# Will this change to a Trainium2 kernel pass its check?

The kernel runs 3 model parts in a row (aimv2, helium, llama1b) on the 8 cores of one Trainium2 chip. It is written with Tile and Bass and kept as a source tree under src/, which a build step joins into one file. The check builds it, runs it in the instruction-level simulator with the race detector on, and compares the outputs with a reference. The source before the change passes.

## The change

~~~diff
--- a/src/common/arena.py
+++ b/src/common/arena.py
@@ -20,12 +20,12 @@
     rows=(0, 1, 2, 3), q=4, k=5, v=6, table=7,
     scores=(0, 1, 2, 3), weights=(4, 7), mix=(5, 6), project=(7, 1, 2, 3),
     gate=(4, 4, 6, 4), up=(5, 5, 7, 5), hidden=(0, 1), down=((6, 7), (2, 3), (2, 3), (2, 3)),
-    fold=(2, 6, 2, 0), out=(2, 3, 0, 3),
+    fold=(2, 6, 2, 0), out=(2, 3, 3, 3),
 )
 HELIUM = SimpleNamespace(
     norm=(1, 0), raw=(6, 6, 4), swapped=(7, 7, 5), scores=((6, 7), (6, 7), (4, 5)), weights=(0, 1), project=(2, 6, 7),
 )
-LLAMA1B = SimpleNamespace(chain=3, qkv=2, past=2, values=2, keys=(2, 3, 4, 5))
+LLAMA1B = SimpleNamespace(chain=3, qkv=2, past=2, values=2, keys=(6, 7, 4, 5))
 class Arena:
     def __init__(self, nc, stack):
         self.nc = nc
--- a/src/helium/loads.py
+++ b/src/helium/loads.py
@@ -13,8 +13,7 @@
     k.stream.load("load_angles", loads)
 def load_front(k, b, after):
     low, high = rows(k, b, 0), rows(k, b, 1)
-    k.stream.load("load_helium", low[:1] + high, after=after)
-    k.stream.load("load_helium_kv", low[1:], queue="scalar", after=after)
+    k.stream.load("load_helium", [low[0], low[1], high[0], low[2], high[1], high[2]], after=after)
 def load_back(k, b, after):
     src = k.ins["helium_w_o"][:, :].rearrange("(k p) c -> p k c", p=P)
     k.stream.load("load_helium_o", pieces(b.wo, b.wo[:], src, 8), after=after)
--- a/src/llama1b/plan.py
+++ b/src/llama1b/plan.py
@@ -4,8 +4,8 @@
 from src.llama1b.config import HEAD, HEADS, KT, OUT, PAIRS, PAST, QUARTERS, ROWS, SEQS, TILES
 CACHE = {
     **per(2, "kc", [P, SEQS // 2, TILES, HEAD], BF16),
+    "keysT": ([P, PAIRS, PAST], BF16),
     "vc": ([P, SEQS, TILES, HEAD], BF16),
-    "keysT": ([P, PAIRS, PAST], BF16),
 }
 FRONT_A = {"wq": ([P, KT, HEADS * HEAD], BF16)}
 FRONT_B = {"wkv": ([P, CORES, 2, 2, HEAD], BF16)}
--- a/src/schedule.py
+++ b/src/schedule.py
@@ -96,23 +96,21 @@
         (turn, a, 3), (rotate, b, 0), (own, a, b, 0), (warm, 4, 3),
         (scores, b, 0, 0), (scores, b, 0, 1), (fold, a, 2), (send_z, a, 2), (warm, 4, 3), (divide, b, 0, 0), (weights, b, 0, 0, dve), (warm, 4, 1),
         (divide, b, 0, 1), (weights, b, 0, 1, dve), (warm, 4, 1), *mix(0),
-        (down, a, 3, dve, act), (send_down, a, 3), (a_up.squares, a, 0, act), (up, a, 0, 0), (a_fold.rows, a, 1),
-        (sq, a, b, 1, dve), (products, a, b, 1, 0), (sums, b, 1), (roots, b, 1), (products, a, b, 1, 1), (rounded, b, 1), (values, b, 1),
-        (a_up.sums, a, 0), (a_up.roots, a, 0),
+        (down, a, 3, dve, act), (send_down, a, 3), (a_up.squares, a, 0, act), (up, a, 0, 0), keys[0], (a_up.sums, a, 0), (a_up.roots, a, 0),
+        (up, a, 0, 1), (a_up.activate, a, 0), keys[1], (a_fold.rows, a, 1), (turn, a, 0), (warm, 3, 1),
         (h_project.run, b, 0), (l_loads.load_front, c, [b.mixR[0]]), (l_loads.load_cache, c, "k", [1], [b.mixR[0]]),
-        (swap, b, 1), (l_enter.pick, b, c), (l_enter.send, c), (table, b, 1), (rotate, b, 1), (own, a, b, 1),
-        (scores, b, 1, 0), (scores, b, 1, 1), keys[0], (fold, a, 3), (send_z, a, 3), keys[1], (up, a, 0, 1), (a_fold.rows, a, 2),
-        (l_enter.gain, c), (l_loads.load_cache, c, "v", [0, 1], [c.xR]), (l_loads.load_back, c, [c.xR]),
-        (divide, b, 1, 0), (divide, b, 1, 1), (l_qkv.products, c, 0), (l_enter.sums, c), (l_enter.roots, c), (a_up.activate, a, 0),
-        (l_qkv.tables, c), (l_qkv.scale_tables, c), (l_qkv.products, c, 1),
-        (l_qkv.rotate, c), (weights, b, 1, 0, act), (weights, b, 1, 1, act), keys[2], keys[3],
-        (l_scores.spread, c), *mix(1), (turn, a, 0), (a_fold.rows, a, 3), (outputs.send_first, a, b), (l_scores.scores, c), (sq, a, b, 2, dve),
+        (sq, a, b, 1, dve), (l_enter.pick, b, c), (l_enter.send, c), (products, a, b, 1, 0), (sums, b, 1), (roots, b, 1), (products, a, b, 1, 1),
+        (rounded, b, 1), (values, b, 1), (fold, a, 3), (send_z, a, 3), (swap, b, 1), (table, b, 1), keys[2], (a_fold.rows, a, 2),
+        (l_enter.gain, c), (l_loads.load_cache, c, "v", [0, 1], [c.xR]), (l_loads.load_back, c, [c.xR]), (rotate, b, 1), (own, a, b, 1),
+        (l_qkv.products, c, 0), (l_enter.sums, c), (l_enter.roots, c), (l_qkv.tables, c), (l_qkv.scale_tables, c), (l_qkv.products, c, 1),
+        (l_qkv.rotate, c), keys[3], (scores, b, 1, 0), (scores, b, 1, 1),
+        (l_scores.spread, c), (a_fold.rows, a, 3), (outputs.send_first, a, b), (warm, 2, 2), (l_scores.scores, c), (sq, a, b, 2, dve),
         (l_scores.exponents, c), (products, a, b, 2, 0), (sums, b, 2), (roots, b, 2), (products, a, b, 2, 1), (l_scores.divide, c), (rounded, b, 2),
         (l_mix.turn, c), (table, b, 2), (swap, b, 2), (values, b, 2),
-        (l_mix.values, c), (rotate, b, 2), (own, a, b, 2), (warm, 6, 2), (l_mix.lift, c), (l_mix.send, c),
-        (scores, b, 2, 0), (scores, b, 2, 1), (down, a, 0, dve, act), (send_down, a, 0), (divide, b, 2, 0), (divide, b, 2, 1),
-        (weights, b, 2, 0, dve), (weights, b, 2, 1, act), *mix(2), (outputs.store_first, a, b), (l_project.run, b, c), (h_project.run, b, 1), (fold, a, 0),
-        (a_fold.rows, a, 0), (warm, 3, 2), (h_project.run, b, 2),
+        (l_mix.values, c), (rotate, b, 2), (own, a, b, 2), (divide, b, 1, 0), (divide, b, 1, 1), (warm, 6, 2), (l_mix.lift, c), (l_mix.send, c),
+        (scores, b, 2, 0), (scores, b, 2, 1), (weights, b, 1, 0, dve), (weights, b, 1, 1, act), *mix(1), (divide, b, 2, 0), (divide, b, 2, 1),
+        (down, a, 0, dve, act), (send_down, a, 0), (weights, b, 2, 0, dve), (weights, b, 2, 1, act), *mix(2), (outputs.store_first, a, b),
+        (l_project.run, b, c), (h_project.run, b, 1), (fold, a, 0), (a_fold.rows, a, 0), (warm, 3, 2), (h_project.run, b, 2),
         (outputs.send_last, a, b, c), (outputs.store_last, a, b, c),
     ]
 
~~~

## Review

The change reorders steps of all three parts in the helium list of schedule.py, moves the PSUM banks of out and keys, merges the helium loads into one queue and swaps the order of keysT and vc. Which files does the source tree hold?

~~~text
$ wc -l src/*
    1 src/NAME
   30 src/aimv2/attention.py
   12 src/aimv2/config.py
   25 src/aimv2/fold.py
   27 src/aimv2/loads.py
   23 src/aimv2/mlp_down.py
   66 src/aimv2/mlp_up.py
   54 src/aimv2/norm.py
   71 src/aimv2/plan.py
   18 src/aimv2/project.py
   62 src/aimv2/qkv.py
  206 src/build.py
   50 src/common/arena.py
   47 src/common/attention.py
   52 src/common/consts.py
   28 src/common/core.py
   48 src/common/exchange.py
   39 src/common/gains.py
   54 src/common/lanes.py
   15 src/common/matmul.py
   33 src/common/norms.py
   24 src/common/places.py
   21 src/common/play.py
    9 src/common/softmax.py
   27 src/common/stream.py
   11 src/common/types.py
    7 src/common/warm.py
   37 src/helium/attention.py
   12 src/helium/config.py
   20 src/helium/loads.py
   27 src/helium/norm.py
   47 src/helium/plan.py
   20 src/helium/project.py
   60 src/helium/qkv.py
   43 src/helium/weights.py
   22 src/llama1b/cache.py
   12 src/llama1b/config.py
   31 src/llama1b/enter.py
   21 src/llama1b/loads.py
   58 src/llama1b/mix.py
   55 src/llama1b/plan.py
   13 src/llama1b/project.py
   44 src/llama1b/qkv.py
   65 src/llama1b/scores.py
   14 src/main.py
   22 src/outputs.py
  117 src/schedule.py
 1800 total
~~~

The file list shows schedule.py of 117 lines, which holds the step order. What order of steps does the whole schedule give before the change, and how are keys and mix built there?

~~~text
$ cat -n src/schedule.py | sed -n '40,117p'
40	            play(k, "aimv2", aimv2(k, a, b, c))
41	            play(k, "helium", helium(k, a, b, c))
42	def enter(k, a, b, c):
43	    dve = k.dve
44	    turn, copy, squares = a_norm.turn, a_norm.copy, a_norm.squares
45	    return [
46	        (a_loads.load_entry, a),
47	        (consts.first,), CUT,
48	        (a_loads.load_index,), (a_loads.load_mlp, a), (h_loads.load_angles, b),
49	        (warm, 7, 4), (turn, a, 0), (copy, a, 0, dve), (squares, a, 0), (warm, 7, 3), CUT,
50	        (gains.turn, 7, 1), CUT,
51	        (turn, a, 1), (copy, a, 1, dve), (squares, a, 1), (turn, a, 2), (copy, a, 2, dve), (squares, a, 2),
52	        (turn, a, 3), (copy, a, 3, dve), (squares, a, 3), (warm, 7, 1), (a_norm.roots, a), (l_loads.load_cache, c, "k", [0], []),
53	        (a_loads.load_own, a),
54	        (consts.rest,), (h_weights.constants, b), CUT,
55	    ]
56	def aimv2(k, a, b, c):
57	    act, dve = k.act, k.dve
58	    scores, exponents, weights, copy, mix, send_mix = a_att.scores, a_att.exponents, a_att.weights, a_att.copy, a_att.mix, a_att.send
59	    project, send_x1 = a_project.run, a_project.send
60	    gain = lambda lane, w, tiles: (a_up.gains, a, lane, w, tiles)
61	    scale = lambda lane, half, tiles: (h_weights.scale, b, lane, half, tiles)
62	    sq, up, sums, roots = a_up.squares, a_up.products, a_up.sums, a_up.roots
63	    activate, turn, down, send_down = a_up.activate, a_up.turn, a_down.run, a_down.send
64	    queries, keys, values = a_qkv.copy_queries, a_qkv.copy_keys, a_qkv.copy_values
65	    return [
66	        (a_qkv.gains_qk, a), (a_qkv.gains_v, a), (a_norm.diagonals, a), (a_qkv.products_qk, a),
67	        (a_qkv.products_v, a, range(6)), (queries, a, 1, 1), (keys, a), (queries, a, 2, 2),
68	        (scores, a, 1), (a_qkv.products_v, a, (6, 7)), (scores, a, 2), (scores, a, 3), (exponents, a, 1), (values, a),
69	        (queries, a, 0, 1), (scores, a, 0), (exponents, a, 2),
70	        (warm, 4, 2), (weights, a, 1), (exponents, a, 3), (warm, 5, 2), (copy, a, 1, dve), (mix, a, 1), (send_mix, a, 1),
71	        (weights, a, 2), (warm, 6, 1), (copy, a, 2, act), (exponents, a, 0), (mix, a, 2), (send_mix, a, 2),
72	        (weights, a, 3), (warm, 5, 2), (copy, a, 3, dve), (mix, a, 3), (send_mix, a, 3),
73	        (gains.turn, 4, 2), (weights, a, 0), (warm, 6, 1), (copy, a, 0, act), (warm, 4, 3),
74	        (project, a, 1), (send_x1, a, 1), gain(dve, a.wg, range(3)), (mix, a, 0),
75	        (project, a, 2), (send_x1, a, 2), (send_mix, a, 0), gain(dve, a.wg, range(3, 8)), gain(act, a.wu, range(2)),
76	        (project, a, 3), (send_x1, a, 3), gain(dve, a.wu, range(4, 8)), gain(act, a.wu, range(2, 4)), (warm, 4, 6),
77	        (sq, a, 1, dve), (h_loads.load_front, b, [a.x1R[1]]),
78	        (up, a, 1, 0), (sums, a, 1), (roots, a, 1), (up, a, 1, 1), (activate, a, 1),
79	        (up, a, 2, 0), (sq, a, 2, dve), (turn, a, 1), (h_weights.twice, b), (sums, a, 2), (roots, a, 2), (warm, 2, 1),
80	        (down, a, 1, dve, act), (send_down, a, 1),
81	        (up, a, 2, 1), scale(dve, 0, range(5)), (activate, a, 2), (sq, a, 3, act), (up, a, 3, 0), scale(dve, 0, (5, 6, 7)),
82	        (sums, a, 3), (roots, a, 3), (turn, a, 2), scale(act, 1, (0,)), (project, a, 0), scale(dve, 1, (5, 6, 7)), (warm, 2, 3),
83	        (a_fold.run, a, 1), (a_fold.send, a, 1), (send_x1, a, 0), scale(act, 1, (1, 2, 3)), (down, a, 2, act, act), (send_down, a, 2), scale(act, 1, (4,)),
84	        (h_weights.add_up, b, (0, 1, 2, 3, 5, 6, 7, 4)), (up, a, 3, 1), (h_weights.angles, b, (7, 6)), (activate, a, 3), (warm, 7, 1),
85	    ]
86	def helium(k, a, b, c):
87	    act, dve = k.act, k.dve
88	    scores, divide, weights, keys = h_att.scores, h_att.divide, h_att.weights, l_cache.steps(k, c)
89	    up, turn, down, send_down, fold, send_z = a_up.products, a_up.turn, a_down.run, a_down.send, a_fold.run, a_fold.send
90	    sq, products, sums, roots, rounded = h_norm.squares, h_qkv.products, h_norm.sums, h_norm.roots, h_qkv.rounded
91	    swap, values, table, rotate, own = h_qkv.swap, h_qkv.values, h_norm.table, h_qkv.rotate, h_project.own_columns
92	    mix = lambda t: [(h_att.mix, b, t, 0), (h_att.mix, b, t, 1), (h_att.send, b, t)]
93	    return [
94	        (sq, a, b, 0, act), (h_loads.load_back, b, [a.zR[0]]), (l_loads.load_queries, c, [a.zR[0]]),
95	        (products, a, b, 0, 0), (sums, b, 0), (roots, b, 0), (products, a, b, 0, 1), (rounded, b, 0), (values, b, 0), (swap, b, 0), (table, b, 0),
96	        (turn, a, 3), (rotate, b, 0), (own, a, b, 0), (warm, 4, 3),
97	        (scores, b, 0, 0), (scores, b, 0, 1), (fold, a, 2), (send_z, a, 2), (warm, 4, 3), (divide, b, 0, 0), (weights, b, 0, 0, dve), (warm, 4, 1),
98	        (divide, b, 0, 1), (weights, b, 0, 1, dve), (warm, 4, 1), *mix(0),
99	        (down, a, 3, dve, act), (send_down, a, 3), (a_up.squares, a, 0, act), (up, a, 0, 0), (a_fold.rows, a, 1),
100	        (sq, a, b, 1, dve), (products, a, b, 1, 0), (sums, b, 1), (roots, b, 1), (products, a, b, 1, 1), (rounded, b, 1), (values, b, 1),
101	        (a_up.sums, a, 0), (a_up.roots, a, 0),
102	        (h_project.run, b, 0), (l_loads.load_front, c, [b.mixR[0]]), (l_loads.load_cache, c, "k", [1], [b.mixR[0]]),
103	        (swap, b, 1), (l_enter.pick, b, c), (l_enter.send, c), (table, b, 1), (rotate, b, 1), (own, a, b, 1),
104	        (scores, b, 1, 0), (scores, b, 1, 1), keys[0], (fold, a, 3), (send_z, a, 3), keys[1], (up, a, 0, 1), (a_fold.rows, a, 2),
105	        (l_enter.gain, c), (l_loads.load_cache, c, "v", [0, 1], [c.xR]), (l_loads.load_back, c, [c.xR]),
106	        (divide, b, 1, 0), (divide, b, 1, 1), (l_qkv.products, c, 0), (l_enter.sums, c), (l_enter.roots, c), (a_up.activate, a, 0),
107	        (l_qkv.tables, c), (l_qkv.scale_tables, c), (l_qkv.products, c, 1),
108	        (l_qkv.rotate, c), (weights, b, 1, 0, act), (weights, b, 1, 1, act), keys[2], keys[3],
109	        (l_scores.spread, c), *mix(1), (turn, a, 0), (a_fold.rows, a, 3), (outputs.send_first, a, b), (l_scores.scores, c), (sq, a, b, 2, dve),
110	        (l_scores.exponents, c), (products, a, b, 2, 0), (sums, b, 2), (roots, b, 2), (products, a, b, 2, 1), (l_scores.divide, c), (rounded, b, 2),
111	        (l_mix.turn, c), (table, b, 2), (swap, b, 2), (values, b, 2),
112	        (l_mix.values, c), (rotate, b, 2), (own, a, b, 2), (warm, 6, 2), (l_mix.lift, c), (l_mix.send, c),
113	        (scores, b, 2, 0), (scores, b, 2, 1), (down, a, 0, dve, act), (send_down, a, 0), (divide, b, 2, 0), (divide, b, 2, 1),
114	        (weights, b, 2, 0, dve), (weights, b, 2, 1, act), *mix(2), (outputs.store_first, a, b), (l_project.run, b, c), (h_project.run, b, 1), (fold, a, 0),
115	        (a_fold.rows, a, 0), (warm, 3, 2), (h_project.run, b, 2),
116	        (outputs.send_last, a, b, c), (outputs.store_last, a, b, c),
117	    ]
~~~

The schedule lines place keys[0] to keys[3] through l_cache.steps. Which banks do those steps take, which engines write and read them, and which tile holds the transposed keys?

~~~text
$ cat -n src/llama1b/cache.py | sed -n '1,22p'
1	from src.common.arena import LLAMA1B, wide
2	from src.common.types import P
3	from src.llama1b.config import HEAD, PAIRS, SEQS, TILES
4	BANKS = LLAMA1B.keys
5	def turn(k, c, first, number, lane, copy):
6	    nc, bank, half = k.nc, k.bank[number], c.kc[first // (PAIRS // 2)]
7	    k.take(k.pe, number)
8	    out = wide(bank)[:].rearrange("p (j t c) -> p j t c", j=2, t=TILES)
9	    for j in range(2):
10	        for t in range(TILES):
11	            for s in range(2):
12	                keys = half[:, (2 * (first + j) + s) % (SEQS // 2), t, :]
13	                inst = nc.tensor.transpose(out[s * HEAD : (s + 1) * HEAD, j, t, :], keys, k.consts.ident[:])
14	    n = k.pe.add(inst)
15	    k.pe.over(half)
16	    lane.wait(n)
17	    dst = c.keysT[:, first : first + 2, :].rearrange("p j (t c) -> p j t c", t=TILES)
18	    c.at["keys", first] = k.give(lane.add(copy(dst, out)), number)
19	    lane.over(bank, c.keysT)
20	def steps(k, c):
21	    act, dve = (k.act, k.nc.scalar.copy), (k.dve, k.nc.vector.tensor_copy)
22	    return [(turn, c, 2 * i, BANKS[i], *(act, dve)[i % 2]) for i in range(4)]
~~~

The cache steps call take, add, give, wait and over, whose meaning the lines so far do not show. How do the lanes order engines and banks?

~~~text
$ cat -n src/common/lanes.py | sed -n '1,54p'
1	from contextlib import contextmanager
2	from dataclasses import dataclass
3	@dataclass(frozen=True)
4	class Mark:
5	    lane: "Lane"
6	    section: int
7	    n: int
8	def flat(marks):
9	    for m in marks:
10	        if isinstance(m, tuple):
11	            yield from flat(m)
12	        elif m is not None:
13	            yield m
14	class Lane:
15	    def __init__(self, tc, engine, name):
16	        self.engine, self.sem = engine, tc.alloc_semaphore(name)
17	        self.n, self.section, self.done = 0, 0, None
18	    def begin(self, section, done):
19	        self.n, self.section, self.done = 0, section, done
20	    def add(self, inst):
21	        inst.then_inc(self.sem, 1)
22	        self.n += 1
23	        return Mark(self, self.section, self.n)
24	    def wait(self, *marks):
25	        last = {}
26	        for m in flat(marks):
27	            if m.section == self.section and m.n > last.get(m.lane.sem.num, m).n - 1:
28	                last[m.lane.sem.num] = m
29	        for m in last.values():
30	            self.engine.wait_ge(m.lane.sem, m.n)
31	    def over(self, *tensors):
32	        self.done.setdefault((self.sem, self.n), []).extend(t[:] for t in tensors)
33	class Lanes:
34	    def __init__(self, tc):
35	        nc = tc.nc
36	        self.tc, self.sections = tc, 0
37	        self.touched = {}
38	        self.pe = Lane(tc, nc.tensor, "pe")
39	        self.act = Lane(tc, nc.scalar, "act")
40	        self.dve = Lane(tc, nc.vector, "dve")
41	        self.pool = Lane(tc, nc.gpsimd, "pool")
42	        self.all = (self.pe, self.act, self.dve, self.pool)
43	    @contextmanager
44	    def section(self, name):
45	        self.sections += 1
46	        self.touched.clear()
47	        done = {}
48	        for lane in self.all:
49	            lane.begin(self.sections, done)
50	        with self.tc.tile_critical(name=name, done=done):
51	            yield
52	            for lane in self.all:
53	                if lane.n:
54	                    lane.over(*self.touched.values())
~~~

k.take and k.give were used in cache.py but not shown. What does the core object hold, and how does it record the last reader of a bank?

~~~text
$ cat -n src/common/core.py | sed -n '1,28p'
1	from src.common.arena import Arena
2	from src.common.consts import Consts
3	from src.common.lanes import Lanes
4	from src.common.stream import Stream
5	class Core(Lanes):
6	    def __init__(self, tc, ins, outs, stack):
7	        super().__init__(tc)
8	        self.nc, self.ins, self.outs = tc.nc, ins, outs
9	        self.arena = Arena(tc.nc, stack)
10	        self.bank = self.arena.bank
11	        self.consts = Consts(self.arena, self.touched)
12	        self.stream = Stream(tc)
13	        self.exchange = None
14	        self.held, self.busy = {}, set()
15	    def take(self, lane, *names):
16	        self.wait_for(lane, *names)
17	        for name in names:
18	            if isinstance(name, int):
19	                assert name not in self.busy, f"bank {name} is still in use"
20	                self.busy.add(name)
21	    def wait_for(self, lane, *names):
22	        assert not self.busy & set(names), f"of banks {names} one is still in use"
23	        lane.wait(*(self.held.get(name) for name in names))
24	    def give(self, mark, *names):
25	        for name in names:
26	            self.held[name] = mark
27	            self.busy.discard(name)
28	        return mark
~~~

core.take asserts at build time that a bank is free and waits on the last holder's mark within a section. How does play split steps into sections, and where do loads and exchanges fall?

~~~text
$ cat -n src/common/play.py | sed -n '1,21p'
1	CUT = "cut"
2	OUTSIDE = ("send", "store", "load")
3	def play(k, name, steps):
4	    inside, count = [], 0
5	    def flush():
6	        nonlocal count
7	        if inside:
8	            with k.section(f"{name}{count}"):
9	                for fn, *args in inside:
10	                    fn(k, *args)
11	            inside.clear()
12	            count += 1
13	    for step in steps:
14	        if step == CUT:
15	            flush()
16	        elif step[0].__name__.split("__")[-1].startswith(OUTSIDE):
17	            flush()
18	            step[0](k, *step[1:])
19	        else:
20	            inside.append(step)
21	    flush()
~~~

With scores for rows 2 now issued before weights for rows 1, which P slot does each head write, and which waits guard its reuse?

~~~text
$ cat -n src/helium/attention.py | sed -n '1,37p'
1	from src.common import attention
2	from src.common.arena import HELIUM
3	from src.common.types import P
4	from src.helium.config import HEADS
5	def slot(t, h):
6	    return (t * HEADS + h) % 3
7	def scores(k, b, t, h):
8	    nc, number, i, keys = k.nc, HELIUM.scores[t][h], t * HEADS + h, (t + 1) * P
9	    bank = k.bank[number]
10	    k.take(k.pe, number)
11	    k.pe.wait(b.at["rotated", t])
12	    nc.tensor.matmul(bank[:, 0:keys], b.qkT[:, h, t * P : keys], b.qkT[:, HEADS, 0:keys], start=True, stop=False)
13	    n = k.pe.add(nc.tensor.matmul(bank[:, t * P : keys], k.consts.ident[:], k.consts.causal[:], start=False, stop=True))
14	    k.pe.over(b.qkT)
15	    k.take(k.act, ("P", slot(t, h)))
16	    scale = (b.rq[t], b.at["scale", t], b.shift[i])
17	    b.at["powered", i] = attention.exponents(k, number, keys, b.nmax[i], b.P[slot(t, h)], b.rsum[i], n, scale)
18	    k.act.over(b.rq[t])
19	def divide(k, b, t, h):
20	    i = t * HEADS + h
21	    b.at["divided", i] = attention.divide(k, (t + 1) * P, b.P[slot(t, h)], b.rsum[i], b.rinv[i], b.at["powered", i])
22	def weights(k, b, t, h, lane):
23	    number, i, keys, s = HELIUM.weights[h], t * HEADS + h, (t + 1) * P, slot(t, h)
24	    n = attention.turn(k, number, keys, b.P[s], b.at.get(("divided", i)))
25	    k.give(n, ("P", s))
26	    k.take(lane, ("PT", s))
27	    b.at["copied", i] = attention.copy(k, number, keys, b.PT[s], n, lane)
28	def mix(k, b, t, h):
29	    number, i, s = HELIUM.scores[t][h], t * HEADS + h, slot(t, h)
30	    bank = k.bank[number]
31	    n = attention.mix(k, number, (t + 1) * P, b.v, b.PT[s], b.at["copied", i], b.at["scaled", t])
32	    k.give(n, ("PT", s))
33	    k.act.wait(n)
34	    k.give(k.act.add(k.nc.scalar.copy(b.mixs[t][:, h, :], bank[:, 0:P])), number)
35	    k.act.over(bank, b.mixs[t])
36	def send(k, b, t):
37	    k.exchange.gather(b.mixR[t][:], b.mixs[t][:], "R p h c -> S p R h c")
~~~

Slots (t*HEADS+h)%3 with HEADS not yet read: (1,0) and (2,1) likely share P[2], where take asserts only on bank numbers. What do the shared scores, divide, weights and mix parts wait for before they overwrite P, PT and the banks?

~~~text
$ cat -n src/common/attention.py | sed -n '1,47p'
1	from src.common import matmul, softmax
2	from src.common.arena import wide
3	from src.common.types import ALU, P
4	def exponents(k, number, keys, nmax, weights, total, scored, scale=None):
5	    nc, bank = k.nc, k.bank[number]
6	    k.dve.wait(scored)
7	    n = k.dve.add(softmax.negated_max(nc, nmax[:], bank[:, 0:keys]))
8	    factor, shift = 1.0, nmax
9	    if scale:
10	        factors, ready, shift = scale
11	        k.dve.wait(n, ready)
12	        n = k.dve.add(nc.vector.tensor_scalar(shift[:], nmax[:], factors[:], None, ALU.mult))
13	        k.dve.over(nmax, factors)
14	        factor = factors[:]
15	    k.act.wait(n)
16	    n = k.act.add(softmax.exponents(nc, weights[:, 0:keys], bank[:, 0:keys], shift[:], total[:], factor))
17	    k.act.over(bank, shift, weights, total)
18	    return k.give(n, number)
19	def turned(bank, keys):
20	    return wide(bank)[:, 0:keys].rearrange("p (j c) -> p j c", c=P)
21	def divide(k, keys, weights, total, inverse, powered):
22	    k.dve.wait(powered)
23	    n = softmax.divide(k, weights[:, 0:keys], total[:], inverse[:])
24	    k.dve.over(weights, total, inverse)
25	    return n
26	def turn(k, number, keys, weights, divided):
27	    bank = k.bank[number]
28	    k.take(k.pe, number)
29	    k.pe.wait(divided)
30	    n = k.pe.add(matmul.turn_blocks(k.nc, turned(bank, keys), weights, k.consts.ident, matmul.even_blocks(keys // P)))
31	    k.pe.over(weights, bank)
32	    return n
33	def copy(k, number, keys, out, ready, lane):
34	    bank = k.bank[number]
35	    lane.wait(ready)
36	    src, dst = turned(bank, keys), out[:, 0 : keys // P, :]
37	    inst = k.nc.scalar.copy(dst, src) if lane is k.act else k.nc.vector.tensor_copy(dst, src)
38	    n = k.give(lane.add(inst), number)
39	    lane.over(bank, out)
40	    return n
41	def mix(k, number, keys, values, weights, *ready):
42	    k.take(k.pe, number)
43	    k.pe.wait(*ready)
44	    pairs = [(values[:, j, :], weights[:, j, :]) for j in range(keys // P)]
45	    n = k.pe.add(matmul.accumulate(k.nc, k.bank[number][:, 0:P], pairs))
46	    k.pe.over(weights, values, k.bank[number])
47	    return n
~~~

The schedule moves products, rounded, values, swap, rotate for helium rows 1. Which banks and shared tiles do they use, and which waits order them?

~~~text
$ cat -n src/helium/qkv.py | sed -n '1,60p'
1	from src.common import matmul
2	from src.common.arena import HELIUM
3	from src.common.types import ACT, ALU, P
4	from src.helium.config import HEADS, KT, z_tile
5	RAW, SWAPPED = HELIUM.raw, HELIUM.swapped
6	N = HEADS + 1
7	def heads(ap):
8	    return ap[:, 0 : N * P].rearrange("p (h c) -> p h c", h=N)
9	def products(k, a, b, t, part):
10	    nc, number = k.nc, RAW[t]
11	    received, z = z_tile(a, t)
12	    raw = k.bank[number]
13	    if part == 0:
14	        k.take(k.pe, number)
15	        k.pe.wait(*(b.at.get(("added", j)) for j in range(KT)))
16	    for h in (range(HEADS), range(HEADS, N))[part]:
17	        inst = matmul.accumulate(nc, raw[:, h * P : (h + 1) * P], [(b.wqkv[:, j, h * P : (h + 1) * P], z[:, j, :]) for j in range(KT)])
18	    if part:
19	        inst = matmul.accumulate(nc, raw[:, N * P :], [(z[:, j, :], b.wqkv[:, j, N * P :]) for j in range(KT)])
20	    b.at["multiplied", t] = k.pe.add(inst)
21	    k.pe.over(received, b.wqkv, raw)
22	def rounded(k, b, t):
23	    raw = k.bank[RAW[t]]
24	    k.take(k.act, ("qkb", t % 2))
25	    k.act.wait(b.at["multiplied", t])
26	    b.at["rounded", t] = k.act.add(k.nc.scalar.copy(b.qkb[t % 2][:], raw[:, 0 : N * P]))
27	    k.act.over(raw, b.qkb[t % 2])
28	def swap(k, b, t):
29	    number = SWAPPED[t]
30	    k.take(k.pe, number)
31	    k.pe.wait(b.at["rounded", t])
32	    n = k.pe.add(k.nc.tensor.matmul(k.bank[number][:, 0 : N * P], k.consts.swap[:], b.qkb[t % 2][:], start=True, stop=True))
33	    b.at["swapped", t] = k.give(n, ("qkb", t % 2))
34	    k.pe.over(b.qkb[t % 2], k.bank[number])
35	def values(k, b, t):
36	    raw = k.bank[RAW[t]]
37	    k.act.wait(b.at["multiplied", t], b.at["rooted", t])
38	    b.at["scaled", t] = k.act.add(k.nc.scalar.activation(b.v[:, t, :], raw[:, N * P :], ACT.Copy, scale=b.r[t][:]))
39	    k.act.over(raw, b.v, b.r[t])
40	def rotate(k, b, t):
41	    nc, raw, swapped, dve = k.nc, k.bank[RAW[t]], k.bank[SWAPPED[t]], k.dve
42	    tokens = slice(t * P, (t + 1) * P)
43	    table = lambda i: b.angles[:, i, tokens].unsqueeze(1).to_broadcast([P, N, P])
44	    k.take(dve, "turned", "angles")
45	    dve.wait(b.at["scaled", t])
46	    n = dve.add(nc.vector.tensor_tensor(b.turnA[:], heads(raw), table(0), ALU.mult))
47	    k.give(n, RAW[t])
48	    dve.over(raw)
49	    dve.wait(b.at["swapped", t])
50	    n = dve.add(nc.vector.tensor_tensor(b.turnB[:], heads(swapped), table(1), ALU.mult))
51	    k.give(n, SWAPPED[t])
52	    dve.over(swapped, b.angles)
53	    dve.wait(n)
54	    last = dve.add(nc.vector.tensor_tensor(b.turnK[:], b.turnA[:, HEADS, :], b.turnB[:, HEADS, :], ALU.add))
55	    n = dve.add(nc.vector.tensor_tensor(b.qkT[:, 0:HEADS, tokens], b.turnA[:, 0:HEADS, :], b.turnB[:, 0:HEADS, :], ALU.add))
56	    dve.wait(last, b.at["tabled", t])
57	    number = HELIUM.norm[t % 2]
58	    n = dve.add(nc.vector.tensor_tensor(b.qkT[:, HEADS, tokens], b.turnK[:], k.bank[number][:, 0:P], ALU.mult))
59	    b.at["rotated", t] = k.give(n, "turned", number)
60	    dve.over(b.qkT, b.turnA, b.turnB, b.turnK, k.bank[number])
~~~

The slot formula in helium/attention.py line 6 uses HEADS from the config. What is its value?

~~~text
$ grep -rnE '^[A-Z_, ]+ = |def z_tile|return' src/helium/config.py
1:TOKENS, HEAD, HEADS = 384, 128, 2
2:TILES = TOKENS // 128
3:KT = 8
4:OUT = 256
5:OUT_KT = 16
6:COLUMNS = 512
7:EPS = 1e-06
8:SCALE = 0.088388348
9:GAIN = 0
10:STAT = 1
11:def z_tile(a, t):
12:    return a.zR[t], a.zR[t][:]
~~~

HEADS is 2, so (1,0) and (2,1) both get slot 2, and no mark joins the ACT write to the PE read.

## Verdict

1. The change moves banks, CACHE order, helium loads and steps; weights(1,0) and weights(1,1) now follow scores(2,0) and scores(2,1).
2. P slots: helium/attention.py line 6 gives (t*HEADS+h)%3, HEADS 2. (1,0) is 2%3=2, (2,1) is 5%3=2: both P[2]. Before, weights(1,0) ran and an outputs send lay between it and scores(2,1). Now both fall after l_mix.send and before the send of mix(1), so play.py puts them in one section.
3. Guard: line 15 takes ("P", 2), but core.py lines 15 to 23 assert bank numbers alone and wait on the held mark. Line 25 gives that mark after the turn, issued later. The turn waits for bank 0 and divided, both marked in earlier sections, which lanes.py line 27 drops. ACT writes P[2] for (2,1) while PE reads it for (1,0), unordered.
4. Banks: keys banks 6, 7, 4, 5 are given within each step; raw and swapped of rows 1 are held on 6 and 7 after keys[1]. No busy assert found there.
5. Step 3 weighs most: data race.

Forecast: data race.

## The check

~~~text
tile_stack_aimv2_helium_llama1b.py: 45 modules, 1637 lines
E   concourse.bass_interp.WorkerRaceCondition: Worker process crashed during simulation: 1 (exit code 1), 2 (exit code 1), 3 (exit code 1), 4 (exit code 1), 5 (exit code 1), 6 (exit code 1), 7 (exit code 1), 8 (exit code 1)
E   Worker 1 raised bass_rust.RaceCondition: Single-core race (core 0)
E   WRITE(timed_kernel/h_P2_280) without proper synchronization with prior op READ(timed_kernel/h_P2_280) which is PE instruction #801, but this WRITE is only synchronized with PE instructions through #800.
E   Prior Instruction I-2762 :  PE Matmult wait:S[dve]>=168 out=[dt.bfloat16@bank0_set:[[1024, 128], [1, 128]]] in=[dt.bfloat16@timed_kernel/ident_94_set:[[128, 128], [1, 128]], dt.bfloat16@timed_kernel/h_P2_280_set:[[384, 128], [1, 128]]] start_tensor_calc=True stop_tensor_calc=True is_transpose=True tile_size=(128, 128) tile_position=(0, 0)  layer=timed_kernel
E   Current Instruction I-2761 : ACT Activation wait:S[pe]>=127 out=[dt.bfloat16@timed_kernel/h_P2_280_set:[[384, 128], [1, 384]], dt.float32@timed_kernel/h_rsum5_270_set:[[1, 128], [1, 1]]] in=[dt.float32@bank5_set:[[512, 128], [1, 384]], dt.float32@timed_kernel/h_shift5_258_set:[[1, 128], [1, 1]], dt.float32@timed_kernel/h_rq2_252_set:[[1, 128], [1, 1]], 0] func=ActivationFunctionType.Exp  update:S[act]++1 layer=timed_kernel
E   Prior READ AP: PhysicalAccessPattern(ap=[[384, 128], [1, 128]], offset=0, dtype=dt.bfloat16, dynamic_ap_info=None, memref='timed_kernel/h_P2_280', memsetref='timed_kernel/h_P2_280_set', shape_register=None, bass_ap=None)
E   Current WRITE AP: PhysicalAccessPattern(ap=[[384, 128], [1, 384]], offset=0, dtype=dt.bfloat16, dynamic_ap_info=None, memref='timed_kernel/h_P2_280', memsetref='timed_kernel/h_P2_280_set', shape_register=None, bass_ap=None)
E   Shadow view of prior READ:278
E   Shadow view of current WRITE:1384
E   Prior Instruction Traceback:
E     File "test_sim_stack_aimv2_helium_llama1b.py", line 1161, in test_tile_stack_aimv2_helium_llama1b
E       _rtest()
E     File "test_sim_stack_aimv2_helium_llama1b.py", line 867, in test_tile_stack_aimv2_helium_llama1b
E       _ret = tile_stack_aimv2_helium_llama1b_kernel(tc, ins, outs)
E     File "src/main.py:14, in tile_stack_aimv2_helium_llama1b_kernel
E       schedule__run(tc, ins, outs)
E     File "src/schedule.py:41, in schedule__run
E       common_play__play(k, "helium", schedule__helium(k, a, b, c))
E     File "src/common/play.py:17, in common_play__play
E       flush()
E     File "src/common/play.py:10, in flush
E       fn(k, *args)
E     File "src/helium/attention.py:24, in helium_attention__weights
E       n = common_attention__turn(k, number, keys, b.P[s], b.at.get(("divided", i)))
E     File "src/common/attention.py:30, in common_attention__turn
E       n = k.pe.add(common_matmul__turn_blocks(k.nc, common_attention__turned(bank, keys), weights, k.consts.ident, common_matmul__even_blocks(keys // common_types__P)))
E     File "src/common/matmul.py:12, in common_matmul__turn_blocks
E       inst = nc.tensor.transpose(out[0:w, j, :], src[:, first : first + w], ident[0:rows, 0:rows])
E   Current Instruction Traceback:
E     File "test_sim_stack_aimv2_helium_llama1b.py", line 1161, in test_tile_stack_aimv2_helium_llama1b
E       _rtest()
E     File "test_sim_stack_aimv2_helium_llama1b.py", line 867, in test_tile_stack_aimv2_helium_llama1b
E       _ret = tile_stack_aimv2_helium_llama1b_kernel(tc, ins, outs)
E     File "src/main.py:14, in tile_stack_aimv2_helium_llama1b_kernel
E       schedule__run(tc, ins, outs)
E     File "src/schedule.py:41, in schedule__run
E       common_play__play(k, "helium", schedule__helium(k, a, b, c))
E     File "src/common/play.py:17, in common_play__play
E       flush()
E     File "src/common/play.py:10, in flush
...
E     File "src/common/softmax.py:5, in common_softmax__exponents
E       return nc.scalar.activation(out, scores, common_types__ACT.Exp, bias=negated, scale=scale, accum_out=total)
E   caused by RuntimeError: in instruction I-2761: OpDebugInfo(OpDebugInfoData { op_name: None, tensorizer_id: None, filename: Some("tile_stack_aimv2_helium_llama1b.py"), lineno: Some(318), bass_funcname: Some("common_softmax__exponents"), kernel_name: Some("test_tile_stack_aimv2_helium_llama1b:timed_kernel"), 
E   (The other workers' errors are in this exception's `raised`, and on stderr.)
1 failed
~~~

## Finding the cause

The check names a PE read and a later ACT write of h_P2. The sizes of the llama1b cache were left open; which values of SEQS, PAIRS and PAST does its config give?

~~~text
$ cat -n src/llama1b/config.py | sed -n '1,12p'
1	SEQS, WIDTH, HEAD, HEADS, PAST = 16, 2048, 64, 4, 512
2	KT = 16
3	TILES = PAST // 128
4	PAIRS = SEQS // 2
5	QUARTERS = 4
6	COLUMNS = (HEADS + 2) * HEAD
7	ROWS = SEQS * HEADS
8	OUT = 256
9	EPS = 1e-06
10	SCALE = 0.125
11	GAIN = 16
12	STAT = 2
~~~

The message points to P[2] of scores(2,1) against weights(1,0). Which exact lines of the changed schedule.py hold these steps, and which steps share their section?

~~~text
$ cat -n src/schedule.py | sed -n '93,117p'
93	    return [
94	        (sq, a, b, 0, act), (h_loads.load_back, b, [a.zR[0]]), (l_loads.load_queries, c, [a.zR[0]]),
95	        (products, a, b, 0, 0), (sums, b, 0), (roots, b, 0), (products, a, b, 0, 1), (rounded, b, 0), (values, b, 0), (swap, b, 0), (table, b, 0),
96	        (turn, a, 3), (rotate, b, 0), (own, a, b, 0), (warm, 4, 3),
97	        (scores, b, 0, 0), (scores, b, 0, 1), (fold, a, 2), (send_z, a, 2), (warm, 4, 3), (divide, b, 0, 0), (weights, b, 0, 0, dve), (warm, 4, 1),
98	        (divide, b, 0, 1), (weights, b, 0, 1, dve), (warm, 4, 1), *mix(0),
99	        (down, a, 3, dve, act), (send_down, a, 3), (a_up.squares, a, 0, act), (up, a, 0, 0), keys[0], (a_up.sums, a, 0), (a_up.roots, a, 0),
100	        (up, a, 0, 1), (a_up.activate, a, 0), keys[1], (a_fold.rows, a, 1), (turn, a, 0), (warm, 3, 1),
101	        (h_project.run, b, 0), (l_loads.load_front, c, [b.mixR[0]]), (l_loads.load_cache, c, "k", [1], [b.mixR[0]]),
102	        (sq, a, b, 1, dve), (l_enter.pick, b, c), (l_enter.send, c), (products, a, b, 1, 0), (sums, b, 1), (roots, b, 1), (products, a, b, 1, 1),
103	        (rounded, b, 1), (values, b, 1), (fold, a, 3), (send_z, a, 3), (swap, b, 1), (table, b, 1), keys[2], (a_fold.rows, a, 2),
104	        (l_enter.gain, c), (l_loads.load_cache, c, "v", [0, 1], [c.xR]), (l_loads.load_back, c, [c.xR]), (rotate, b, 1), (own, a, b, 1),
105	        (l_qkv.products, c, 0), (l_enter.sums, c), (l_enter.roots, c), (l_qkv.tables, c), (l_qkv.scale_tables, c), (l_qkv.products, c, 1),
106	        (l_qkv.rotate, c), keys[3], (scores, b, 1, 0), (scores, b, 1, 1),
107	        (l_scores.spread, c), (a_fold.rows, a, 3), (outputs.send_first, a, b), (warm, 2, 2), (l_scores.scores, c), (sq, a, b, 2, dve),
108	        (l_scores.exponents, c), (products, a, b, 2, 0), (sums, b, 2), (roots, b, 2), (products, a, b, 2, 1), (l_scores.divide, c), (rounded, b, 2),
109	        (l_mix.turn, c), (table, b, 2), (swap, b, 2), (values, b, 2),
110	        (l_mix.values, c), (rotate, b, 2), (own, a, b, 2), (divide, b, 1, 0), (divide, b, 1, 1), (warm, 6, 2), (l_mix.lift, c), (l_mix.send, c),
111	        (scores, b, 2, 0), (scores, b, 2, 1), (weights, b, 1, 0, dve), (weights, b, 1, 1, act), *mix(1), (divide, b, 2, 0), (divide, b, 2, 1),
112	        (down, a, 0, dve, act), (send_down, a, 0), (weights, b, 2, 0, dve), (weights, b, 2, 1, act), *mix(2), (outputs.store_first, a, b),
113	        (l_project.run, b, c), (h_project.run, b, 1), (fold, a, 0), (a_fold.rows, a, 0), (warm, 3, 2), (h_project.run, b, 2),
114	        (outputs.send_last, a, b, c), (outputs.store_last, a, b, c),
115	    ]
~~~

Only part of the output was printed after the verdict. Do the lines of check.log name any other tensor or instruction pair than h_P2 in the race?

~~~text
$ grep -rnE 'without proper synchronization|RaceCondition|Conflict|Semaphore' check.log
33:bass_rust.RaceCondition: Single-core race (core 5)
105:bass_rust.RaceCondition: Single-core race (core 1)
177:bass_rust.RaceCondition: Single-core race (core 7)
249:bass_rust.RaceCondition: Single-core race (core 4)
321:bass_rust.RaceCondition: Single-core race (core 3)
393:bass_rust.RaceCondition: Single-core race (core 6)
465:bass_rust.RaceCondition: Single-core race (core 2)
537:bass_rust.RaceCondition: Single-core race (core 0)
605:E   concourse.bass_interp.WorkerRaceCondition: Worker process crashed during simulation: 1 (exit code 1), 2 (exit code 1), 3 (exit code 1), 4 (exit code 1), 5 (exit code 1), 6 (exit code 1), 7 (exit code 1), 8 (exit code 1)
606:E   Worker 1 raised bass_rust.RaceCondition: Single-core race (core 0)
607:E   WRITE(timed_kernel/h_P2_280) without proper synchronization with prior op READ(timed_kernel/h_P2_280) which is PE instruction #801, but this WRITE is only synchronized with PE instructions through #800.
~~~

The grep shows a RaceCondition on each of eight cores and names a tensor, h_P2, in line 607 alone, for core 0; config gives 16 sequences and 8 pairs, so kc0, kc1, keysT and vc fill 24 KiB per partition. Lines 110 to 112 of schedule.py show the two scores before the weights. Does moving weights(1,0) ahead of scores(2,1) clear the race?

The race detector names h_P2: a PE transpose, from weights in helium/attention.py line 24, reads it, and an ACT Exp, from exponents for h_rsum5, writes it while ordered with PE only through #800, not the read #801. Slots are (t*2+h)%3, so weights(1,0) and scores(2,1) share P[2]. The change put scores(2,1) before weights(1,0) in one line of schedule.py, line 111, within one section. The take of ("P", 2) at line 15 therefore precedes the give at line 25 and finds no mark of that read. Before the change, weights(1,0) came first, with sends between. A cure is to issue weights(1,0) between scores(2,0) and scores(2,1), so the take waits on its mark.

~~~diff
--- a/src/schedule.py
+++ b/src/schedule.py
@@ -108,7 +108,7 @@
         (l_scores.exponents, c), (products, a, b, 2, 0), (sums, b, 2), (roots, b, 2), (products, a, b, 2, 1), (l_scores.divide, c), (rounded, b, 2),
         (l_mix.turn, c), (table, b, 2), (swap, b, 2), (values, b, 2),
         (l_mix.values, c), (rotate, b, 2), (own, a, b, 2), (divide, b, 1, 0), (divide, b, 1, 1), (warm, 6, 2), (l_mix.lift, c), (l_mix.send, c),
-        (scores, b, 2, 0), (scores, b, 2, 1), (weights, b, 1, 0, dve), (weights, b, 1, 1, act), *mix(1), (divide, b, 2, 0), (divide, b, 2, 1),
+        (scores, b, 2, 0), (weights, b, 1, 0, dve), (scores, b, 2, 1), (weights, b, 1, 1, act), *mix(1), (divide, b, 2, 0), (divide, b, 2, 1),
         (down, a, 0, dve, act), (send_down, a, 0), (weights, b, 2, 0, dve), (weights, b, 2, 1, act), *mix(2), (outputs.store_first, a, b),
         (l_project.run, b, c), (h_project.run, b, 1), (fold, a, 0), (a_fold.rows, a, 0), (warm, 3, 2), (h_project.run, b, 2),
         (outputs.send_last, a, b, c), (outputs.store_last, a, b, c),
~~~

The ACT write of P[2] for (2,1) will wait for the PE read of P[2] for (1,0), so the race on h_P2 should go away. The kernel likely passes, since scores(2,0) uses P[1] and weights(1,1) uses P[0].

~~~text
tile_stack_aimv2_helium_llama1b.py: 45 modules, 1637 lines
Relative error of output 0 in the simulator: 3.684e-03
Relative error of output 1 in the simulator: 6.046e-03
Relative error of output 2 in the simulator: 7.651e-03
1 passed
~~~

## Why

In src/helium/attention.py, slot(t, h) is (t * HEADS + h) % 3, so with HEADS 2 weights(1,0) and scores(2,1) share tile P[2]. The changed src/schedule.py issued scores(2,1) before weights(1,0) in one section. The take of ("P", 2) for ACT therefore came before weights(1,0) gave its mark, and nothing ordered ACT's Exp after PE's transpose. The detector raised RaceCondition: the write to h_P2 was synchronized with PE through #800, while the read was #801. Moving only weights(1,0) ahead of scores(2,1), with the change's other edits kept, let the kernel pass. In these runs, issuing the earlier row's weights before the later row's scores on the same P slot held, while the reverse order inside one section failed.

Read before the verdict: src/schedule.py:40-117, src/llama1b/cache.py:1-22, src/common/lanes.py:1-54, src/common/core.py:1-28, src/common/play.py:1-21, src/helium/attention.py:1-37, src/common/attention.py:1-47, src/helium/qkv.py:1-60.
